# Will this change to a Trainium2 kernel pass its check?

The kernel runs 3 model parts in a row (tinystar, lstm, stablelm) on the 8 cores of one Trainium2 chip. It is written with Tile and Bass and kept as a source tree under src/, which a build step joins into one file. The check builds it, runs it in the instruction-level simulator with the race detector on, and compares the outputs with a reference. The source before the change passes.

## The change

~~~diff
--- a/src/duet.py
+++ b/src/duet.py
@@ -90,18 +90,18 @@
     def pieces(self):
         low, high, y0, y1 = (0, 1), (2, 3), list(self.outputs.y0.values()), self.outputs.y1
         return (
-            (self.second_drive, self.pump(2), self.warm(4), self.turn(9)),
-            (self.own_inputs(0), self.pump(2), self.drive(1, low + high), self.own_rows(0), self.first_rows(0), self.drive(2, low), self.decode.prepare,
-             self.turn(3), self.stored(y0[0])),
+            (self.second_drive, self.pump(2), self.drive(1, low), self.warm(2), self.turn(9)),
+            (self.own_inputs(0), self.pump(2), self.drive(1, high), self.own_rows(0), self.first_rows(0), self.drive(2, low), self.decode.prepare,
+             self.turn(3)),
             (self.pump(3), self.drive(2, high), self.drive(3, low + high), self.warm(4, 7), self.own_inputs(1), self.fold(1), self.own_inputs(2)),
-            (self.pump(2), self.turned, self.fold(2), self.qkv(0), self.qkv(1), self.rotate, self.stored(y0[1])),
+            (self.pump(2), self.turned, self.fold(2), self.qkv(0), self.qkv(1), self.rotate, self.stored(y0[0])),
             (self.own_columns, self.pump(2), self.queries, self.scores(0), self.pump(1), self.rows(0), self.new_scores, self.scores(1), self.weigh(0),
              self.rows(1)),
             (self.pump(2), self.scores(2), self.scores(3), self.rows(2), self.spread(0), self.rows(3), self.weigh(2), self.qkv(2), self.mixed(0), self.weigh(3),
-             self.spread(1), self.stored(*y0[2:4])),
+             self.spread(1), self.stored(y0[1])),
             (self.pump(3), self.mixed(1), self.spread(2), self.own_rows(3), self.spread(3), self.mixed(2), self.taken(0), self.decode.new_share, self.mixed(3),
-             self.stored(y0[4])),
-            (self.own_rows(2, 4, 5, 6), self.stored(y0[5], y1[0])),
+             self.stored(y0[2])),
+            (self.own_rows(2, 4, 5, 6), self.stored(y0[3], y1[0])),
         )
     def sends(self):
         ls, sl, out = self.ls, self.sl, self.outputs
@@ -110,16 +110,14 @@
         mixes = [lambda h=h: self.exchange.gather(sl.mixall[h][:].rearrange("p r u b -> p r (u b)"), sl.mixt[h][:].rearrange("p u b -> p (u b)"))
                  for h in range(2)]
         ahead = {2: [lambda: self.exchange.gather(sl.x[:], ls.first[:])], 7: mixes}
-        inputs = lambda i: [lambda: start.send_inputs(ls, self.exchange, i)]
-        behind = (inputs(1) + first(0), inputs(2) + first(1) + store(0), [], first(2) + store(1), first(3, 0), first(4) + store(2, 3), first(5) + store(4),
-                  self.rows_sent(1) + store(5) + [lambda i=i: out.store_rows(i, act=True) for i in range(2)])
+        behind = ([lambda: start.send_inputs(ls, self.exchange, 2)], first(0), [], first(1) + store(0), first(2, 0), first(3) + store(1), store(2),
+                  store(3) + [lambda: out.store_rows(0, act=True)])
         return [(ahead.get(n, []), b) for n, b in enumerate(behind)]
-    def rows_sent(self, *pairs):
-        return [lambda: self.exchange.to_first(*(self.outputs.rows(self.ls, i) for i in pairs))]
     def run(self, outputs):
         self.outputs = outputs
         lanes, arena, c, ls, sl, ahead = self.lanes, self.arena, self.c, self.ls, self.sl, self.ahead()
-        start.send_inputs(ls, self.exchange, 0)
+        for i in range(2):
+            start.send_inputs(ls, self.exchange, i)
         with Section(lanes, "start_state") as s:
             start.start_state(s, arena, c, ls)
             for n in (1, 2):
@@ -137,10 +135,11 @@
             output.run(lanes, arena, sl, half)
         with Section(lanes, "rows") as s:
             self.own_rows(7)(s)
-        rows = [outputs.rows(ls, *at) for at in ((2,), (3, 0), (3, 1))]
+        rows = [outputs.rows(ls, *at) for at in ((1,), (2,), (3, 0), (3, 1))]
         last = [(sl.y2all[half][part], sl.y2[half][part], lambda r, half=half, part=part: sl.y2all[half][part, r, :], range(8))
                 for half, part in enumerate((slice(0, 64), slice(64, 128)))]
-        self.exchange.to_first(*rows[:2], *last, rows[2], settle=ls.y0[:])
+        self.exchange.to_first(*rows[:3], *last, rows[3], settle=ls.y0[:])
+        outputs.store_rows(1, act=True)
         for at in ((2,), (3, 0), (3, 1)):
             outputs.store_rows(*at)
         for half in range(2):
--- a/src/lstm/config.py
+++ b/src/lstm/config.py
@@ -3,7 +3,7 @@
 FT = 6
 FIRST_I, PER = 32, 12
 IN, FORGET, CELL, OUT = range(4)
-AHEAD = (2, 4, 2)
+AHEAD = (2, 2, 4)
 def sent(n):
     i = 0
     while n >= AHEAD[i]:
--- a/src/lstm/steps.py
+++ b/src/lstm/steps.py
@@ -26,7 +26,7 @@
             piece(s)
     for send in sends[0]:
         send()
-    exchange.gather(p.state[n][:], p.send[t][:])
+    exchange.gather(p.state[n][:], p.send[t][:], hold=n == 0)
     for send in sends[1]:
         send()
 
--- a/src/outputs.py
+++ b/src/outputs.py
@@ -1,7 +1,7 @@
 from src.common.types import BF16, P
 from src.lstm.config import SEQS, STEPS
 from src.tinystar.config import D
-TOKENS = ((0, 1), (2, 3), (4,), (5,), (6,), (7,))
+TOKENS = ((0, 1), (2, 3), (4, 5), (6, 7))
 class Outputs:
     def __init__(self, nc, outs, pid):
         self.nc, self.outs, self.pid = nc, outs, pid
--- a/src/schedule.py
+++ b/src/schedule.py
@@ -4,7 +4,7 @@
 from src.common.order import Lanes
 from src.common.stream import RING, Stream
 from src.duet import Duet, Early
-from src.outputs import Outputs
+from src.outputs import TOKENS, Outputs
 from src.lstm import load as lstm_load
 from src.lstm.config import AHEAD, STEPS
 from src.lstm.plan import Plan as LstmPlan
@@ -14,7 +14,7 @@
 from src.tinystar import layers as tinystar
 from src.tinystar import load as tinystar_load
 from src.tinystar.plan import Plan as TinystarPlan
-SENDS = 2 + 2 * 2 + len(AHEAD) + STEPS + 6 + 1 + STEPS // 2 + 1 + 2 + 2 + 1
+SENDS = 2 + 2 * 2 + len(AHEAD) + STEPS + len(TOKENS) + 1 + STEPS // 2 + 1 + 2 + 2 + 1
 DMAS = RING + 5
 def all_loads(ins, c, ts, ls, sl):
     first, second = tinystar_load.loads(ins, ts, 0), tinystar_load.loads(ins, ts, 1)
~~~

## Review

The change moves sends and drives between steps in src/duet.py, alters AHEAD and adds hold to one gather. The diff's first hunk is in src/duet.py: what do the pieces and the drives touch?

~~~text
$ cat -n src/duet.py | sed -n '1,80p'
1	from src.common import norm
2	from src.common.order import Section
3	from src.common.types import Act
4	from src.common.warm import warm
5	from src.lstm import cell, project, start, steps
6	from src.lstm.config import CELL, FORGET, IN, OUT
7	from src.stablelm import attend, heads, load, output
8	class Early:
9	    def __init__(self, lanes, arena, c, ls, sl, keys, ins, vectors):
10	        self.arena, self.c, self.ls, self.sl, self.keys, self.ins, self.lane = arena, c, ls, sl, keys, ins, vectors
11	    def vectors(self, s):
12	        load.small(s, self.ins, self.sl, self.lane)
13	    def columns(self, s):
14	        load.columns(s, self.arena, self.c, self.sl, 4)
15	    def hidden(self, s):
16	        self.keys.turn(s, 20)
17	    def wait(self, s):
18	        heads.shift(s, self.arena, self.c, self.sl, 0, 4)
19	        heads.fold(s, self.sl, 0)
20	    def hand_over(self, s, ready):
21	        start.turned(s, self.arena, self.c, self.ls, ready)
22	class Duet:
23	    def __init__(self, lanes, arena, c, ls, sl, keys, stream, exchange):
24	        self.lanes, self.arena, self.c, self.ls, self.sl, self.stream, self.exchange = lanes, arena, c, ls, sl, stream, exchange
25	        self.keys, self.decode, self.own = keys, attend.Decode(lanes.nc, arena, c, sl), lanes.dma()
26	    def turn(self, n):
27	        return lambda s: self.keys.turn(s, n)
28	    def pump(self, n, behind=False):
29	        def piece(s):
30	            if behind:
31	                s.sp.wait(s.dve, s.dve.n)
32	            self.stream.pump(s, n, 2)
33	        return piece
34	    def drive(self, i, quarters, step=(0, 1)):
35	        return lambda s: cell.drive(s, self.arena, self.ls, i, quarters, step)
36	    def second_drive(self, s):
37	        self.drive(0, range(4), (1,))(s)
38	    def fold(self, n):
39	        return lambda s: heads.fold(s, self.sl, n)
40	    def warm(self, n, bank=5):
41	        def piece(s):
42	            warm(s, self.arena, bank, self.c.ident[:], self.ls.w_back[:, 0, :], n)
43	            s.done(s.pe, self.c.ident)
44	        return piece
45	    def stored(self, *tensors):
46	        return lambda s: s.hold(s.dve, s.stated + 1, *tensors)
47	    def own_inputs(self, i):
48	        return lambda s: project.own_columns(s, self.c, self.ls, s.dve, i)
49	    def own_rows(self, *steps):
50	        def piece(s):
51	            for i, n in enumerate(steps):
52	                project.rows(s, self.arena, self.c, self.ls, n, 7 - i % 2, s.dve if i % 2 else s.act)
53	        return piece
54	    def first_rows(self, n):
55	        return lambda s: project.first_rows(s, self.arena, self.ls, n, 6)
56	    def own_columns(self, s):
57	        load.own_input(s, self.c, self.sl, self.own)
58	    def qkv(self, part):
59	        return lambda s: heads.project(s, self.arena, self.c, self.sl, part)
60	    def rotate(self, s):
61	        heads.rotate(s, self.sl)
62	    def queries(self, s):
63	        heads.spread(s, self.arena, self.c, self.sl, self.decode)
64	    def new_scores(self, s):
65	        heads.new_scores(s, self.arena, self.sl)
66	    def scores(self, g):
67	        return lambda s: self.decode.scores(s, g)
68	    def rows(self, *groups):
69	        return lambda s: self.decode.rows(s, *groups)
70	    def weigh(self, g):
71	        return lambda s: self.decode.weigh(s, g)
72	    def spread(self, g):
73	        return lambda s: self.decode.spread(s, g)
74	    def mixed(self, g):
75	        return lambda s: self.decode.mix(s, g)
76	    def taken(self, half):
77	        def piece(s):
78	            self.decode.take(s, 2 * half)
79	            self.decode.take(s, 2 * half + 1)
80	        return piece
~~~

Lines 34-35 of src/duet.py hand drives to cell.drive with a step pair, and stored uses s.hold. In the rest of src/duet.py, in what order do sections, sends and input transfers stand before the change?

~~~text
$ cat -n src/duet.py | sed -n '81,155p'
81	    def total(self, half):
82	        return lambda s: self.decode.total(s, half)
83	    def turned_mix(self, half):
84	        return lambda s: self.decode.turn(s, half)
85	    def ahead(self):
86	        return {0: {FORGET: (self.warm(3),)}, 2: {FORGET: (self.own_rows(1),), IN: (self.first_rows(1),)}, 5: {FORGET: (self.weigh(1),)},
87	                7: {FORGET: (self.taken(1),), CELL: (self.total(0), self.total(1)), OUT: (self.turned_mix(0), self.turned_mix(1))}}
88	    def turned(self, s):
89	        heads.turned(s, self.arena, self.c, self.sl)
90	    def pieces(self):
91	        low, high, y0, y1 = (0, 1), (2, 3), list(self.outputs.y0.values()), self.outputs.y1
92	        return (
93	            (self.second_drive, self.pump(2), self.warm(4), self.turn(9)),
94	            (self.own_inputs(0), self.pump(2), self.drive(1, low + high), self.own_rows(0), self.first_rows(0), self.drive(2, low), self.decode.prepare,
95	             self.turn(3), self.stored(y0[0])),
96	            (self.pump(3), self.drive(2, high), self.drive(3, low + high), self.warm(4, 7), self.own_inputs(1), self.fold(1), self.own_inputs(2)),
97	            (self.pump(2), self.turned, self.fold(2), self.qkv(0), self.qkv(1), self.rotate, self.stored(y0[1])),
98	            (self.own_columns, self.pump(2), self.queries, self.scores(0), self.pump(1), self.rows(0), self.new_scores, self.scores(1), self.weigh(0),
99	             self.rows(1)),
100	            (self.pump(2), self.scores(2), self.scores(3), self.rows(2), self.spread(0), self.rows(3), self.weigh(2), self.qkv(2), self.mixed(0), self.weigh(3),
101	             self.spread(1), self.stored(*y0[2:4])),
102	            (self.pump(3), self.mixed(1), self.spread(2), self.own_rows(3), self.spread(3), self.mixed(2), self.taken(0), self.decode.new_share, self.mixed(3),
103	             self.stored(y0[4])),
104	            (self.own_rows(2, 4, 5, 6), self.stored(y0[5], y1[0])),
105	        )
106	    def sends(self):
107	        ls, sl, out = self.ls, self.sl, self.outputs
108	        first = lambda n, *rows: [lambda: self.exchange.to_first(*(out.rows(ls, i) for i in rows), kept=[out.tokens(ls, n)])]
109	        store = lambda *ns: [lambda: out.store_tokens(*ns)]
110	        mixes = [lambda h=h: self.exchange.gather(sl.mixall[h][:].rearrange("p r u b -> p r (u b)"), sl.mixt[h][:].rearrange("p u b -> p (u b)"))
111	                 for h in range(2)]
112	        ahead = {2: [lambda: self.exchange.gather(sl.x[:], ls.first[:])], 7: mixes}
113	        inputs = lambda i: [lambda: start.send_inputs(ls, self.exchange, i)]
114	        behind = (inputs(1) + first(0), inputs(2) + first(1) + store(0), [], first(2) + store(1), first(3, 0), first(4) + store(2, 3), first(5) + store(4),
115	                  self.rows_sent(1) + store(5) + [lambda i=i: out.store_rows(i, act=True) for i in range(2)])
116	        return [(ahead.get(n, []), b) for n, b in enumerate(behind)]
117	    def rows_sent(self, *pairs):
118	        return [lambda: self.exchange.to_first(*(self.outputs.rows(self.ls, i) for i in pairs))]
119	    def run(self, outputs):
120	        self.outputs = outputs
121	        lanes, arena, c, ls, sl, ahead = self.lanes, self.arena, self.c, self.ls, self.sl, self.ahead()
122	        start.send_inputs(ls, self.exchange, 0)
123	        with Section(lanes, "start_state") as s:
124	            start.start_state(s, arena, c, ls)
125	            for n in (1, 2):
126	                heads.shift(s, arena, c, sl, n, 1 + n)
127	            c.table(s, Act.Exp)
128	        for n, (pieces, sends) in enumerate(zip(self.pieces(), self.sends())):
129	            steps.run(lanes, arena, c, ls, n, self.stream, self.exchange, pieces, sends, ahead.get(n, {}))
130	            if n == 2:
131	                with Section(lanes, "statistics") as s:
132	                    heads.statistics(s, sl)
133	                norm.power(lanes, c, sl, self.exchange.cc.last_trigger)
134	                with Section(lanes, "centre") as s:
135	                    heads.centre(s, sl)
136	        for half in range(2):
137	            output.run(lanes, arena, sl, half)
138	        with Section(lanes, "rows") as s:
139	            self.own_rows(7)(s)
140	        rows = [outputs.rows(ls, *at) for at in ((2,), (3, 0), (3, 1))]
141	        last = [(sl.y2all[half][part], sl.y2[half][part], lambda r, half=half, part=part: sl.y2all[half][part, r, :], range(8))
142	                for half, part in enumerate((slice(0, 64), slice(64, 128)))]
143	        self.exchange.to_first(*rows[:2], *last, rows[2], settle=ls.y0[:])
144	        for at in ((2,), (3, 0), (3, 1)):
145	            outputs.store_rows(*at)
146	        for half in range(2):
147	            outputs.store_last(sl.y2all[half], half)
~~~

The diff adds hold to a gather in src/lstm/steps.py; src/duet.py line 5 imports that module. In the whole module, which step does n mean, and which state buffer does each step's matmul and gather use?

~~~text
$ cat -n src/lstm/steps.py | sed -n '1,60p'
1	from src.common.order import Section
2	from src.lstm import cell
3	def run(lanes, arena, c, p, n, stream, exchange, pieces, sends, ahead):
4	    i, t = divmod(n, 2)
5	    with Section(lanes, f"step{n}") as s:
6	        s.early(s.pe, arena.pairs[cell.PAIR[i]])
7	        s.early(s.act, p.gate, p.prod, arena.pairs[cell.PAIR[i]])
8	        s.early(s.dve, p.gate, p.prod, *p.cell, p.send[t])
9	        state = p.state[n - 1] if n else p.h0t
10	        if n == 0:
11	            for q in cell.ORDER:
12	                cell.back(s, arena, p, 0, 0, q, state)
13	        def add(q):
14	            for piece in ahead.get(q, ()):
15	                piece(s)
16	            if n == 0:
17	                cell.drive(s, arena, p, 0, (q,), (0,))
18	                return s.pe.n
19	            return s.pe.mark(cell.back(s, arena, p, i, t, q, state))
20	        cell.advance(s, arena, p, i, t, add)
21	        s.give(p.w_back.name, s.pe)
22	        s.done(s.pe, p.w_back, state, arena.pairs[cell.PAIR[i]])
23	        s.stated = s.dve.n - 1
24	        stream.behind(s, s.dve, s.stated)
25	        for piece in pieces:
26	            piece(s)
27	    for send in sends[0]:
28	        send()
29	    exchange.gather(p.state[n][:], p.send[t][:])
30	    for send in sends[1]:
31	        send()
~~~

The pieces at src/duet.py line 35 call cell.drive. In src/lstm/cell.py, which PSUM bank does drive i with its quarters write, and which inputs does it read?

~~~text
$ cat -n src/lstm/cell.py | sed -n '1,70p'
1	from src.common.types import P, Act, Alu
2	from src.lstm.config import CELL, FORGET, FT, IN, KT, OUT, SEQS, sent
3	PAIR = (0, 1, 0, 2)
4	ORDER = (FORGET, IN, CELL, OUT)
5	def gate(arena, i, t, q):
6	    bank = t if q in (FORGET, CELL) else 1 - t
7	    return arena.bank(2 * PAIR[i] + bank)[:, q * SEQS:(q + 1) * SEQS]
8	def inner(q):
9	    return 1.0 if q == CELL else 0.5
10	def fold(s, p):
11	    both = p.w_in[:, 0:2, :]
12	    s.dve.mark(s.lanes.nc.vector.tensor_tensor(both, both, p.w_in[:, FT:KT, :], Alu.add))
13	    s.hand(s.dve, p.w_in)
14	def drive(s, arena, p, i, quarters, steps=(0, 1)):
15	    nc = s.lanes.nc
16	    s.claim(s.pe, ("gates", PAIR[i]))
17	    for q in quarters:
18	        for t in steps:
19	            out = gate(arena, i, t, q)
20	            for k in range(FT):
21	                last = nc.tensor.matmul(out, lhsT=p.w_in[:, k, q * P:(q + 1) * P], rhs=p.inputs(2 * i + t, k), start=i > 0 and q == IN and k == 0,
22	                                        stop=False, skip_group_check=True)
23	    s.pe.mark(last)
24	    s.done(s.pe, p.w_in, *(p.xt[sent(2 * i + t)[0]] for t in steps), arena.pairs[PAIR[i]])
25	def back(s, arena, p, i, t, q, state):
26	    for k in range(KT):
27	        last = s.lanes.nc.tensor.matmul(gate(arena, i, t, q), lhsT=p.w_back[:, k, q * P:(q + 1) * P], rhs=state[:, k, :],
28	                                        start=i + t == 0 and q in (FORGET, IN) and k == 0, stop=k == KT - 1, skip_group_check=True)
29	    return last
30	def advance(s, arena, p, i, t, add):
31	    nc = s.lanes.nc
32	    old, new = p.cell[t], p.cell[1 - t]
33	    over = {CELL: FORGET, OUT: IN}
34	    read = {}
35	    for q in ORDER:
36	        if q in over:
37	            s.pe.wait(s.act, read[over[q]])
38	        s.act.wait(s.pe, add(q))
39	        read[q] = s.act.mark(nc.scalar.activation(p.gate[:, q, :], gate(arena, i, t, q), Act.Tanh, bias=p.b_gate[:, q:q + 1], scale=inner(q)))
40	        if q == IN:
41	            s.dve.wait(s.act, read[FORGET])
42	            s.dve.mark(nc.vector.scalar_tensor_tensor(p.prod[:, 1, :], p.gate[:, FORGET, :], 1.0, old[:], Alu.add, Alu.mult))
43	        if q == CELL:
44	            s.dve.wait(s.act, read[q])
45	            s.dve.mark(nc.vector.scalar_tensor_tensor(p.prod[:, 0, :], p.gate[:, IN, :], 1.0, p.gate[:, q, :], Alu.add, Alu.mult))
46	            s.dve.wait_self()
47	            summed = s.dve.mark(nc.vector.tensor_tensor(p.prod[:, 1, :], p.prod[:, 0, :], p.prod[:, 1, :], Alu.add))
48	    s.give(("gates", PAIR[i]), s.act)
49	    s.done(s.act, arena.pairs[PAIR[i]])
50	    s.act.wait(s.dve, summed)
51	    n = s.act.mark(nc.scalar.activation(p.prod[:, 0, :], p.prod[:, 1, :], Act.Tanh, scale=0.5))
52	    s.dve.wait(s.act, read[OUT])
53	    s.dve.mark(nc.vector.tensor_scalar(p.gate[:, OUT, :], p.gate[:, OUT, :], 0.5, 0.5, Alu.mult, Alu.add))
54	    s.dve.wait_self()
55	    s.dve.mark(nc.vector.tensor_scalar(new[:], p.prod[:, 1, :], 0.5, None, Alu.mult))
56	    s.dve.wait(s.act, n)
57	    s.hand(s.act, p.gate, p.prod)
58	    s.done(s.act, p.b_gate)
59	    s.dve.mark(nc.vector.tensor_tensor(p.send[t][:], p.gate[:, OUT, :], p.prod[:, 0, :], Alu.mult))
60	    s.hand(s.dve, p.send[t])
61	    s.dve.mark(nc.vector.engine_nop())
62	    s.hand(s.dve, p.gate, p.prod, *p.cell)
~~~

The diff changes AHEAD, TOKENS and SENDS and calls store_rows and send_inputs earlier or later. A grep of src for these names and for sent: which lines derive shapes or counts from them?

~~~text
$ grep -rnE 'AHEAD|sent\(|TOKENS|SENDS|\.drives?\b|send_inputs|store_rows|hold|\.first\b|own_columns' src
src/duet.py:35:        return lambda s: cell.drive(s, self.arena, self.ls, i, quarters, step)
src/duet.py:37:        self.drive(0, range(4), (1,))(s)
src/duet.py:46:        return lambda s: s.hold(s.dve, s.stated + 1, *tensors)
src/duet.py:48:        return lambda s: project.own_columns(s, self.c, self.ls, s.dve, i)
src/duet.py:56:    def own_columns(self, s):
src/duet.py:94:            (self.own_inputs(0), self.pump(2), self.drive(1, low + high), self.own_rows(0), self.first_rows(0), self.drive(2, low), self.decode.prepare,
src/duet.py:96:            (self.pump(3), self.drive(2, high), self.drive(3, low + high), self.warm(4, 7), self.own_inputs(1), self.fold(1), self.own_inputs(2)),
src/duet.py:98:            (self.own_columns, self.pump(2), self.queries, self.scores(0), self.pump(1), self.rows(0), self.new_scores, self.scores(1), self.weigh(0),
src/duet.py:112:        ahead = {2: [lambda: self.exchange.gather(sl.x[:], ls.first[:])], 7: mixes}
src/duet.py:113:        inputs = lambda i: [lambda: start.send_inputs(ls, self.exchange, i)]
src/duet.py:115:                  self.rows_sent(1) + store(5) + [lambda i=i: out.store_rows(i, act=True) for i in range(2)])
src/duet.py:117:    def rows_sent(self, *pairs):
src/duet.py:122:        start.send_inputs(ls, self.exchange, 0)
src/duet.py:145:            outputs.store_rows(*at)
src/outputs.py:4:TOKENS = ((0, 1), (2, 3), (4,), (5,), (6,), (7,))
src/outputs.py:8:        self.y0 = {cores: nc.dram_tensor(f"y0all{cores[0]}", [P, len(cores), D], BF16) for cores in TOKENS}
src/outputs.py:13:        cores = TOKENS[n]
src/outputs.py:21:            cores = TOKENS[n]
src/outputs.py:24:    def store_rows(self, i, *steps, act=False):
src/tinystar/config.py:2:TOKENS, D, HEADS, E, FFN = 1024, 768, 12, 64, 3072
src/schedule.py:9:from src.lstm.config import AHEAD, STEPS
src/schedule.py:17:SENDS = 2 + 2 * 2 + len(AHEAD) + STEPS + 6 + 1 + STEPS // 2 + 1 + 2 + 2 + 1
src/schedule.py:42:        tinystar_load.first(s, ins, c, ts, lanes.dma())
src/schedule.py:48:    with Exchange(tc, SENDS, buffers) as exchange:
src/common/order.py:50:    def hold(self, lane, n, *tensors):
src/common/exchange.py:17:    def gather(self, every, mine, pattern="R p f -> S p R f", hold=False):
src/common/exchange.py:21:        self.cc.wait_inc(sem, inc, acquire=[every], block_collective=hold)
src/lstm/config.py:6:AHEAD = (2, 4, 2)
src/lstm/config.py:7:def sent(n):
src/lstm/config.py:9:    while n >= AHEAD[i]:
src/lstm/config.py:10:        n, i = n - AHEAD[i], i + 1
src/lstm/start.py:4:from src.lstm.config import AHEAD, FIRST_I, KT, PER, SEQS
src/lstm/start.py:18:def send_inputs(p, exchange, i):
src/lstm/start.py:19:    first, n = sum(AHEAD[:i]), AHEAD[i]
src/lstm/project.py:7:def own_columns(s, c, p, lane, i):
src/lstm/project.py:23:    i, at = sent(n)
src/lstm/project.py:40:    out = p.first[part, :]
src/lstm/project.py:46:    s.hand(s.dve, p.first)
src/lstm/cell.py:24:    s.done(s.pe, p.w_in, *(p.xt[sent(2 * i + t)[0]] for t in steps), arena.pairs[PAIR[i]])
src/lstm/plan.py:3:from src.lstm.config import AHEAD, FT, HID, KT, PER, SEQS, STEPS, sent
(45 lines in all)
~~~

The grep listed users: src/common/exchange.py line 21 turns hold into block_collective, and AHEAD sizes the sends in src/lstm/start.py. Following hold into the exchange: what do gather, to_first and their waits do, and which slots and semaphores does each send take?

~~~text
$ cat -n src/common/exchange.py | sed -n '1,80p'
1	from concourse import mybir
2	from concourse.replica_groups import get_cc_xor_peer_info
3	from src.common.types import CORES, GROUPS
4	NODE = 128
5	class Exchange:
6	    def __init__(self, tc, sems, buffers):
7	        self.tc, self.used = tc, 0
8	        self.open = tc.collective(replica_groups=GROUPS, shared_outs=buffers, sems=sems)
9	    def __enter__(self):
10	        self.cc = self.open.__enter__()
11	        self.own = self.cc.sems[-1]
12	        return self
13	    def __exit__(self, *args):
14	        if args[0] is None:
15	            assert self.used + 1 == len(self.cc.sems), f"{self.used} sends"
16	        return self.open.__exit__(*args)
17	    def gather(self, every, mine, pattern="R p f -> S p R f", hold=False):
18	        sem = self.cc.sems[self.used]
19	        self.used += 1
20	        inc = self.cc.remote_dma_broadcast_einops(every, mine, remote_sem=sem, repeat=pattern)
21	        self.cc.wait_inc(sem, inc, acquire=[every], block_collective=hold)
22	    def to_peer(self, other, mine):
23	        sem = self.cc.sems[self.used]
24	        self.used += 1
25	        for arm in self.tc.SwitchCoreId([mybir.EngineType.Pool], n=NODE):
26	            peer = get_cc_xor_peer_info(arm.logical, 2)
27	            self.cc.remote_dma(other, mine, remote_sem=sem, pid=peer.peer_pid, routing_id=peer.peer_routing_id, dma_engine_mask=peer.peer_dma_mask)
28	        self.cc.wait_inc(sem, get_cc_xor_peer_info(0, 2).peer_dma_mask.bit_count(), acquire=[other])
29	    def to_first(self, *sends, kept=(), settle=None):
30	        sends = (*kept, *sends)
31	        sems = self.cc.sems[self.used:self.used + len(sends)]
32	        self.used += len(sends)
33	        peers = [get_cc_xor_peer_info(r, r) for r in range(CORES)]
34	        for arm in self.tc.SwitchCoreId([mybir.EngineType.Pool], n=NODE):
35	            r = arm.logical % CORES
36	            peer = get_cc_xor_peer_info(arm.logical, r)
37	            for sem, (every, mine, slot, cores) in zip(sems, sends):
38	                if r in cores:
39	                    own = self.own if any(mine is other[1] for other in kept) else None
40	                    self.cc.remote_dma(slot(r), mine, remote_sem=sem, pid=peer.peer_pid, routing_id=peer.peer_routing_id,
41	                                       dma_engine_mask=peer.peer_dma_mask, local_sem=own)
42	                if r == 0:
43	                    self.cc.wait_inc(sem, sum(peers[q].peer_dma_mask.bit_count() for q in cores), acquire=[every])
44	            if settle is not None:
45	                self.cc.wait_inc(self.own, peer.peer_dma_mask.bit_count(), acquire_for_writing=[settle], block_collective=True)
~~~

The grep showed src/lstm/plan.py imports AHEAD and sent, and src/lstm/start.py cuts by sum(AHEAD[:i]). A grep of src/lstm for these names and for the input tiles: how is xt allocated, and who reads it?

~~~text
$ grep -rnE 'plan.py|AHEAD|sent|xt|x_all|inputs|own|PER|first' src/lstm
src/lstm/config.py:4:FIRST_I, PER = 32, 12
src/lstm/config.py:6:AHEAD = (2, 4, 2)
src/lstm/config.py:7:def sent(n):
src/lstm/config.py:9:    while n >= AHEAD[i]:
src/lstm/config.py:10:        n, i = n - AHEAD[i], i + 1
src/lstm/start.py:4:from src.lstm.config import AHEAD, FIRST_I, KT, PER, SEQS
src/lstm/start.py:7:    for h, (lane, first, n) in enumerate(((s.act, 0, 4), (s.dve, 4, 2))):
src/lstm/start.py:10:        k = moves.turn(s, c, ps, [p.y0[:, f * P:(f + 1) * P] for f in range(first, first + n)])
src/lstm/start.py:11:        src = ps.rearrange("p (f i) -> p f i", i=P)[:, :, FIRST_I:].rearrange("p f (s b) -> p f s b", b=PER)
src/lstm/start.py:12:        moves.copy_after(s, lane, out[:, first:first + n], src, (s.pe, k))
src/lstm/start.py:18:def send_inputs(p, exchange, i):
src/lstm/start.py:19:    first, n = sum(AHEAD[:i]), AHEAD[i]
src/lstm/start.py:20:    exchange.gather(p.xt[i][:], p.xsend[:, first:first + n].rearrange("p n f b -> p (n f b)"))
src/lstm/start.py:26:    natural = lambda t: t.rearrange("p (k b r) -> p k r b", r=8, b=PER)
src/lstm/project.py:5:from src.lstm.config import FT, KT, PER, SEQS, sent
src/lstm/project.py:7:def own_columns(s, c, p, lane, i):
src/lstm/project.py:9:    src = p.xt[i][:].rearrange("p r (n f b) -> p n f r b", f=FT, b=PER)[:, :, bass.ds(c.pid % FT, 1)]
src/lstm/project.py:10:    out = p.xown[i][:].rearrange("p n (f r b) -> p n f r b", f=1, r=8)
src/lstm/project.py:12:    s.give(p.xown[i].name, lane)
src/lstm/project.py:13:    s.hand(lane, p.xown[i])
src/lstm/project.py:14:    s.done(lane, p.xt[i])
src/lstm/project.py:23:    i, at = sent(n)
src/lstm/project.py:24:    s.claim(s.pe, bank, p.xown[i].name)
src/lstm/project.py:26:        nc.tensor.matmul(ps, lhsT=p.state[n][:, k, :], rhs=p.w_own[:, k, :], start=k == 0, stop=False)
src/lstm/project.py:27:    nc.tensor.matmul(ps, lhsT=p.xown[i][:, at, :], rhs=c.ident[:], start=False, stop=False)
src/lstm/project.py:29:    s.done(s.pe, p.w_own, p.state[n], p.xown[i], p.b_out, c.ident, c.ones, arena.pairs[bank // 2])
src/lstm/project.py:35:def first_rows(s, arena, p, n, bank):
src/lstm/project.py:40:    out = p.first[part, :]
src/lstm/project.py:46:    s.hand(s.dve, p.first)
src/lstm/cell.py:2:from src.lstm.config import CELL, FORGET, FT, IN, KT, OUT, SEQS, sent
src/lstm/cell.py:21:                last = nc.tensor.matmul(out, lhsT=p.w_in[:, k, q * P:(q + 1) * P], rhs=p.inputs(2 * i + t, k), start=i > 0 and q == IN and k == 0,
src/lstm/cell.py:24:    s.done(s.pe, p.w_in, *(p.xt[sent(2 * i + t)[0]] for t in steps), arena.pairs[PAIR[i]])
src/lstm/plan.py:3:from src.lstm.config import AHEAD, FT, HID, KT, PER, SEQS, STEPS, sent
src/lstm/plan.py:5:    def inputs(self, n, k):
src/lstm/plan.py:6:        i, at = sent(n)
src/lstm/plan.py:7:        return self.xt[i][:].rearrange("p r (n f b) -> p n f r b", f=FT, b=PER)[:, at, k]
src/lstm/plan.py:10:        self.xt = [early.take(f"ls_xt{i}", [P, 8, n * FT * PER], BF16) for i, n in enumerate(AHEAD)]
src/lstm/plan.py:16:        self.xown = []
src/lstm/plan.py:17:        for i, n in enumerate(AHEAD):
src/lstm/plan.py:18:            self.xown.append(arena.place(f"ls_xown{i}", [P, n, SEQS], BF16, at))
(48 lines in all)
~~~

src/duet.py line 46 uses s.hold and steps.py uses early, give and done. In src/common/order.py, how do claim, give, done and hold order the matmuls, and what does hold do with tensors?

~~~text
$ cat -n src/common/order.py | sed -n '1,80p'
1	class Lane:
2	    def __init__(self, engine, sem):
3	        self.engine, self.sem, self.n, self.seen = engine, sem, 0, {}
4	    def mark(self, inst, by=1):
5	        inst.then_inc(self.sem, by)
6	        self.n += by
7	        return self.n
8	    def wait(self, other, n):
9	        if n > self.seen.get(other, 0):
10	            self.engine.wait_ge(other.sem, n)
11	            self.seen[other] = n
12	    def wait_self(self):
13	        self.wait(self, self.n)
14	class Lanes:
15	    def __init__(self, tc, dmas):
16	        nc = tc.nc
17	        self.tc, self.nc = tc, nc
18	        self.spare = [tc.alloc_semaphore(f"dma{i}") for i in range(dmas)]
19	        self.pe = Lane(nc.tensor, tc.alloc_semaphore("lane_pe"))
20	        self.act = Lane(nc.scalar, tc.alloc_semaphore("lane_act"))
21	        self.dve = Lane(nc.vector, tc.alloc_semaphore("lane_dve"))
22	        self.pool = Lane(nc.gpsimd, tc.alloc_semaphore("lane_pool"))
23	        self.sp = Lane(nc.sync, None)
24	        self.dmas = []
25	    def dma(self):
26	        lane = Lane(None, self.spare.pop(0))
27	        self.dmas.append(lane)
28	        return lane
29	class Section:
30	    def __init__(self, lanes, name):
31	        self.lanes, self.name, self.keys, self.credits, self.arrivals = lanes, name, {}, {}, {}
32	        self.ends, self.hands, self.banks, self.started = {}, [], {}, []
33	        self.pe, self.act, self.dve, self.pool, self.sp = lanes.pe, lanes.act, lanes.dve, lanes.pool, lanes.sp
34	    def _all(self):
35	        return [self.pe, self.act, self.dve, self.pool, self.sp, *self.lanes.dmas]
36	    def __enter__(self):
37	        for lane in self._all():
38	            lane.n, lane.seen = 0, {}
39	        self.guard = self.lanes.tc.tile_critical(name=self.name, done=self.keys)
40	        self.guard.__enter__()
41	        return self
42	    def done(self, lane, *tensors):
43	        self.banks.update({(lane, t.name): (lane.n, t) for t in tensors if t.name.startswith("banks")})
44	        self.ends.setdefault(lane, {}).update((t.name, t) for t in tensors if not t.name.startswith("banks"))
45	    def hand(self, lane, *tensors, skip=0):
46	        self.hands.append((lane, lane.n + skip, tensors))
47	    def alone(self, c, lane, *tensors):
48	        self.hand(lane, *tensors)
49	        lane.mark(lane.engine.copy(c.spark[:], c.minus_half[:]) if lane is self.act else lane.engine.engine_nop())
50	    def hold(self, lane, n, *tensors):
51	        self.hands.append((lane, n, tensors))
52	        self.early(self.sp, *tensors)
53	    def early(self, lane, *tensors):
54	        lane.engine.clobber_nop([lane.engine.lower_ap(t[:]) for t in tensors])
55	    def give(self, what, lane, n=None):
56	        self.credits.setdefault(what, []).append((lane, lane.n if n is None else n))
57	    def claim(self, lane, *what):
58	        for one in what:
59	            for other, n in self.credits.pop(one, ()):
60	                lane.wait(other, n)
61	    def arrived(self, lane, tensor):
62	        for dma, n in self.arrivals.get(tensor.name, ()):
63	            lane.wait(dma, n)
64	    def load(self, lane, out, in_, *tensors, engine=None, run=None):
65	        cap = {"max_dma_last_dim": run} if run else {}
66	        n = lane.mark((engine or self.lanes.nc.sync).dma_start(out=out, in_=in_, **cap), 16)
67	        if tensors:
68	            self.done(lane, *tensors)
69	        return n
70	    def __exit__(self, *args):
71	        if args[0] is None:
72	            for (lane, _), (n, bank) in self.banks.items():
73	                self.keys.setdefault((lane.sem, n), []).append(bank[:])
74	            for lane, n, tensors in self.hands:
75	                self.keys.setdefault((lane.sem, min(n, lane.n)), []).extend(t[:] for t in tensors)
76	            for lane in self._all():
77	                if lane.n:
78	                    self.keys.setdefault((lane.sem, lane.n), []).extend(t[:] for t in self.ends.get(lane, {}).values())
79	        return self.guard.__exit__(*args)
~~~

The exchange lines show a semaphore for every send and hold passed on as block_collective. AHEAD sets the sizes of xt in src/lstm/plan.py line 10 and those of xown in the loop at line 17. In that file, where do xt, xown, xsend and state lie, and where does the changed order of sizes move xt?

~~~text
$ cat -n src/lstm/plan.py | sed -n '1,60p'
1	from src.common.types import BF16, F32, P
2	from src.common.norm import STATS
3	from src.lstm.config import AHEAD, FT, HID, KT, PER, SEQS, STEPS, sent
4	class Plan:
5	    def inputs(self, n, k):
6	        i, at = sent(n)
7	        return self.xt[i][:].rearrange("p r (n f b) -> p n f r b", f=FT, b=PER)[:, at, k]
8	    def __init__(self, arena):
9	        early = arena.region("act", skip=3072)
10	        self.xt = [early.take(f"ls_xt{i}", [P, 8, n * FT * PER], BF16) for i, n in enumerate(AHEAD)]
11	        act = arena.region("act", skip=12 * 1024)
12	        self.state = [act.take(f"ls_state{i}", [P, KT, SEQS], BF16) for i in range(STEPS)]
13	        h0t = act.at
14	        self.h0t = act.take("ls_h0t", [P, KT, SEQS], BF16)
15	        at = h0t
16	        self.xown = []
17	        for i, n in enumerate(AHEAD):
18	            self.xown.append(arena.place(f"ls_xown{i}", [P, n, SEQS], BF16, at))
19	            at += n * SEQS * 2
20	        act = arena.region("act", skip=36 * 1024)
21	        self.send = [act.take(f"ls_send{i}", [P, SEQS], BF16) for i in range(2)]
22	        self.cell = [act.take(f"ls_cell{i}", [P, SEQS], F32) for i in range(2)]
23	        self.gate = act.take("ls_gate", [P, 4, SEQS], F32)
24	        self.prod = act.take("ls_prod", [P, 2, SEQS], F32)
25	        self.xsend = act.take("ls_xsend", [P, STEPS, FT, PER], BF16)
26	        self.y1 = [act.take(f"ls_y1{i}", [SEQS, 2, P], BF16) for i in range(3)] + [act.take(f"ls_y13{i}", [SEQS, 1, P], BF16) for i in range(2)]
27	        self.y0 = arena.region("act", skip=46080).take("y0", [P, FT * P], BF16)
28	        const = arena.region("const", skip=11 * 1024)
29	        self.w_own = const.take("ls_w_own", [P, KT, P], BF16)
30	        self.b_out = const.take("ls_b_out", [P, P], BF16)
31	        self.b_in = const.take("ls_b_in", [4, P], BF16)
32	        self.b_gate = const.take("ls_b_gate", [P, 4], F32)
33	        self.natural = const.take("ls_natural", [SEQS, SEQS], BF16)
34	        raw = arena.region("raw")
35	        self.w_in = raw.take("ls_w_in", [P, KT, 4 * P], BF16)
36	        self.w_back = raw.take("ls_w_back", [P, KT, 4 * P], BF16)
37	        keys = arena.region("keys", skip=60 * 1024 + P)
38	        self.h0 = [keys.take(f"ls_h0{i}", [SEQS, HID // 2], BF16) for i in range(2)]
39	        late = arena.region("ring", skip=62 * 1024)
40	        self.c0 = late.take("ls_c0", [SEQS, P], BF16)
41	        self.first = late.take("ls_first", [P, P // 2 + STATS], F32)
42	    def rows(self, n):
43	        return (self.y1[n // 2], n % 2) if n < STEPS - 2 else (self.y1[n - 3], 0)
~~~

The grep in src shows src/schedule.py opens the exchange with SENDS and buffers at line 48. Which tiles are shared buffers there, and what stands before Duet.run?

~~~text
$ cat -n src/schedule.py | sed -n '14,90p'
14	from src.tinystar import layers as tinystar
15	from src.tinystar import load as tinystar_load
16	from src.tinystar.plan import Plan as TinystarPlan
17	SENDS = 2 + 2 * 2 + len(AHEAD) + STEPS + 6 + 1 + STEPS // 2 + 1 + 2 + 2 + 1
18	DMAS = RING + 5
19	def all_loads(ins, c, ts, ls, sl):
20	    first, second = tinystar_load.loads(ins, ts, 0), tinystar_load.loads(ins, ts, 1)
21	    keys = stablelm_load.cache(sl.raw, ins["stablelm_k_past"])
22	    values = stablelm_load.cache(sl.values, ins["stablelm_v_past"])
23	    w_q, w_k, w_v, w_o = stablelm_load.weights(ins, sl)
24	    slots = ts.slots.tensors
25	    for i, load in enumerate(values[12:]):
26	        load.over(sl.keys[i])
27	    for i, slot in ((0, 1), (2, 2), (4, 3), (6, 4)):
28	        for load in values[i:i + 2]:
29	            load.over(slots[slot])
30	    w_back, w_in, h0a, h0b, c0, b_in, b_out, w_own = lstm_load.loads(ins, c, ls)
31	    for slot, loads in ((0, w_q), (5, w_k), (6, (c0, *w_v))):
32	        for load in loads:
33	            load.over(slots[slot])
34	    return [*first, *second[:3], w_back, w_in, h0a, h0b, b_in, b_out, w_own, *second[3:], c0, *w_k, *keys[:12], *w_q, *keys[12:15], *w_v,
35	            *values[:2], keys[15], *values[2:], *w_o]
36	def run(tc, ins, outs):
37	    nc = tc.nc
38	    arena, lanes = Arena(nc), Lanes(tc, DMAS)
39	    ts, ls, sl = TinystarPlan(arena), LstmPlan(arena), StablelmPlan(arena)
40	    stream = Stream(lanes)
41	    def first(s, c):
42	        tinystar_load.first(s, ins, c, ts, lanes.dma())
43	    c = Consts(lanes, arena, first, (*ts.rows, ls.b_out, sl.bias))
44	    outputs = Outputs(nc, outs, c.pid)
45	    stream.add(all_loads(ins, c, ts, ls, sl))
46	    keys, vectors = Keys(sl), [lanes.dma() for _ in range(2)]
47	    buffers = [*(t[:] for t in (*ts.kvall, *ts.htx, ts.partx, *ls.xt, *ls.state, sl.x, *sl.mixall, *sl.y2all)), *outputs.buffers()]
48	    with Exchange(tc, SENDS, buffers) as exchange:
49	        tinystar.run(lanes, arena, c, ts, stream, exchange, ins, vectors, ls.y0, Early(lanes, arena, c, ls, sl, keys, ins, vectors[1]))
50	        Duet(lanes, arena, c, ls, sl, keys, stream, exchange).run(outputs)
~~~

src/common/exchange.py line 21 passes block_collective to the library, whose meaning decides the order on the queue. A grep of lib for it: where does the library name it?

~~~text
$ grep -rnE block_collective lib/concourse
(library or docs, not printed)
~~~

src/lstm/plan.py keeps xt at 3072 with a skip of 12*1024 for state, and block_collective makes Pool execute the wait. Step 0 now drives into pair 1, and xt[1] is sent before start_state. A grep of src: which tiles of other plans are taken in region act, and does turn take a bank?

~~~text
$ grep -rnE 'region\("act"|[^.](act|early)\.take\(f?"[^l]|place\(f?"[^l]|class Keys|def turn|arena\.bank\(' src
src/duet.py:26:    def turn(self, n):
src/duet.py:83:    def turned_mix(self, half):
src/duet.py:88:    def turned(self, s):
src/tinystar/start.py:31:    gap = arena.region("act", skip=36 * 1024).take("gap", [P, 2 * P], F32)
src/tinystar/project.py:36:    out = arena.bank(0)[:, 0:P]
src/tinystar/project.py:46:        out = arena.bank(bank)[:, 0:P]
src/tinystar/plan.py:6:        act = arena.region("act")
src/tinystar/plan.py:7:        self.x = [act.take(f"ts_x{name}", [P, D], BF16) for name in ("h", "l")]
src/tinystar/plan.py:8:        self.kvall = [act.take("ts_kvall0", [P, 8, P], BF16)]
src/tinystar/plan.py:10:        self.wkv = [act.take("ts_wkv0", [P, KT, P], BF16)]
src/tinystar/plan.py:11:        act = arena.region("act", skip=12 * 1024)
src/tinystar/plan.py:12:        self.kvall.append(act.take("ts_kvall1", [P, 8, P], BF16))
src/tinystar/plan.py:14:        self.wkv.append(act.take("ts_wkv1", [P, KT, P], BF16))
src/tinystar/plan.py:15:        self.xn = act.take("ts_xn", [P, D], BF16)
src/tinystar/plan.py:16:        self.ht = act.take("ts_ht", [P, KT, P], BF16)
src/tinystar/plan.py:17:        self.qt = act.take("ts_qt", [P, GROUPS, 512], BF16)
src/tinystar/plan.py:18:        self.kt = act.take("ts_kt", [P, JT, P], BF16)
src/tinystar/plan.py:19:        self.kv = act.take("ts_kv", [P, P], BF16)
src/tinystar/plan.py:20:        self.vrow = act.take("ts_vrow", [P, JT, P], BF16)
src/tinystar/plan.py:21:        self.vt = act.take("ts_vt", [P, JT, E + 2], BF16)
src/tinystar/plan.py:22:        self.st = act.take("ts_st", [P, 2, 6], F32)
src/tinystar/plan.py:23:        self.mv = act.take("ts_mv", [P, 2], F32)
src/tinystar/plan.py:24:        self.rstd = act.take("ts_rstd", [P, 1], F32)
src/tinystar/plan.py:25:        self.top = act.take("ts_top", [P, 12], BF16)
src/tinystar/plan.py:27:        self.pt = [act.take(f"ts_pt{i}", [P, 512], BF16) for i in range(4)]
src/tinystar/plan.py:28:        self.htx = [arena.place(f"ts_htx{l}", [P, KT, P], BF16, at) for l, at in enumerate(wkv)]
src/tinystar/plan.py:29:        self.part, self.partx = (arena.place(f"ts_{name}", [P, D], BF16, pt + at) for name, at in (("part", 0), ("partx", 2048)))
src/tinystar/plan.py:30:        self.inv = act.take("ts_inv", [P, 4], F32)
src/tinystar/plan.py:31:        self.quotient = act.take("ts_quotient", [P, 4, E], BF16)
src/tinystar/plan.py:32:        self.mix = act.take("ts_mix", [P, KT, P], BF16)
src/tinystar/plan.py:33:        self.x32 = act.take("ts_x32", [P, D], F32)
src/tinystar/plan.py:34:        self.hid = act.take("ts_hid", [P, 2, UT, P], BF16)
src/tinystar/plan.py:35:        self.tokens = arena.region("act", skip=37 * 1024).take("ts_tokens", [P, D], BF16)
src/tinystar/plan.py:38:        late = arena.region("act", skip=43904)
src/tinystar/ffn.py:16:    return arena.bank(2 + h)[:, 0:PARTS[h].stop - PARTS[h].start]
src/tinystar/ffn.py:57:                last = nc.tensor.matmul(arena.bank(bank)[:, i * P:(i + 1) * P], lhsT=w[:, k, :], rhs=ht[:, k, :], start=k == 0, stop=k == KT - 1)
src/tinystar/ffn.py:64:            counts[side, t] = s.act.mark(nc.scalar.activation(p.hid[:, side, t, :], arena.bank(bank)[:, i * P:(i + 1) * P], Act.Gelu_apprx_tanh,
src/tinystar/ffn.py:68:        out = arena.bank(6 + h)[:, 0:cols.stop - cols.start]
src/tinystar/attend.py:44:            out = self.arena.bank(bank + b // 4)
src/tinystar/attend.py:50:        ps = self.arena.bank(bank, 2 if m > 1 else 1)
(96 lines in all)
~~~

The grep answered the first half for tinystar alone: region act holds its x at 0, kvall0 from 3072, and kvall1, wkv1 and further tiles from 12*1024. It cut off at 40 of 96 lines, so stablelm's tiles in region act and whether keys.turn takes a bank were not shown and stay open, as does the library text on block_collective.

## Verdict

1. The change makes AHEAD (2, 2, 4), sends xt[0] and xt[1] before start_state and xt[2] behind step 0, drives low quarters of pair 1 in step 0, and merges token sends.
2. Placement: plan.py line 10 gives n*1152 bytes each: 3072-5376, 5376-7680, 7680-12288. The end is 12*1024, where state begins. xown still totals 1536 bytes, the size of h0t.
3. Inputs: sent maps steps 2, 3 to xt[1] and 4 to 7 to xt[2]; cell.py line 24 names those tiles. xt[1] leaves before step 0 and xt[2] before step 1, so no wait points forward.
4. Gates: IN carries start and lies in low, in both banks; high follows in step 1 without start. Whether turn(9), between them, takes a bank was not read: open, likely none in pair 1.
5. Remote writes: kvall0, wkv0 and htx0 of the first layer likely are the old tenants, likely finished before any peer's second-layer share. xt[2] now follows a Pool wait for state[0], likely replacing the wait through step 1.
6. That wait follows the core's own send, so no cycle is seen; the library text stays unread.
7. Semaphores: SENDS falls from 34 to 32, matching two fewer token sends; the send of rows 1 only moves. Each stored piece follows its send.
8. The remote overwrite weighs most and likely comes out ordered.

Forecast: passes.

## The check

~~~text
tile_stack_tinystar_lstm_stablelm.py: 35 modules, 1835 lines
Relative error of output 0 in the simulator: 4.566e-03
Relative error of output 1 in the simulator: 4.889e-03
Relative error of output 2 in the simulator: 6.002e-03
1 passed
~~~

## What the pass rests on

The changed kernel passed, with SENDS counts and banks not refuted. The earlier grep pointed to lib/concourse/open_sends.py line 656, whose message names a wait with block_collective. The lines around that message:

~~~text
$ cat -n lib/concourse/open_sends.py | sed -n '590,668p'
(library or docs, not printed)
~~~

The earlier grep also pointed to lib/concourse/tile.py lines 607 to 806 for block_collective. The wait's description and code there: what does a wait executed on Pool hold back?

~~~text
$ cat -n lib/concourse/tile.py | sed -n '730,808p'
(library or docs, not printed)
~~~

For a wait on one of the block's own semaphores, those lines of lib/concourse/tile.py say that with block_collective=True Pool executes it, and whatever the same collective sends, signals or waits for after it is not issued until the semaphore has reached its count. A grep of src/stablelm/plan.py: which of its tiles lie in region act between 7680 and 12288, where ls_xt2 now lies?

~~~text
$ grep -rnE 'region\(|\.take\(|\.place\(' src/stablelm/plan.py
8:        const = arena.region("const", skip=14 * KB + 512)
9:        self.rows = const.take("sl_rows", [2 * KT, P], BF16)
10:        self.gain = const.take("sl_gain", [P, KT], F32)
11:        self.shift = const.take("sl_shift", [P, KT], BF16)
12:        self.shifted = const.take("sl_shifted", [P, 6], F32)
13:        self.bias = const.take("sl_bias", [P, 3 * OWN], BF16)
14:        self.cs16 = const.take("sl_cs16", [P, 4, ROT], BF16)
15:        self.cs = const.take("sl_cs", [P, 4, ROT], F32)
16:        self.stack = const.take("sl_stack", [P, OWN // HEADS], BF16)
17:        self.place = const.take("sl_place", [P, PER], F32)
18:        self.quarter = const.take("sl_quarter", [P, GROUPS], F32)
19:        self.w = [arena.region("ring", skip=skip * KB).take(f"sl_w{n}", [P, KT, OWN], BF16) for n, skip in (("q", 0), ("k", 45), ("v", 54))]
20:        self.w_o = arena.region("ring", skip=45 * KB).take("sl_w_o", [P, KT, OWN], BF16)
21:        keys = arena.region("keys")
22:        self.keys = [keys.take(f"sl_k{i}", [P, CHUNK, P, 2], BF16) for i in range(BATCH // CHUNK)]
23:        keys = arena.region("keys", skip=P)
24:        self.raw = [keys.take(f"sl_raw{i}", [P, CHUNK, RUN], BF16) for i in range(BATCH // CHUNK)]
26:        self.values = [arena.region(name, skip=skip).take(f"sl_v{i}", [P, CHUNK, RUN], BF16) for i, (name, skip) in enumerate(places)]
27:        early = arena.region("act")
28:        self.x = early.take("sl_x", [P, 8, P // 2 + STATS], F32)
29:        self.xown = early.take("sl_xown", [P, OWN], BF16)
30:        self.mv = early.take("sl_mv", [P, 2], F32)
31:        self.rstd = early.take("sl_rstd", [P, 1], F32)
32:        self.stat = early.take("sl_stat", [P, 8, GROUPS], F32)
33:        early = arena.region("act", skip=26112)
34:        self.ht = early.take("sl_ht", [P, KT // 2, P], BF16)
35:        self.m1 = early.take("sl_m1", [P, HEADS, P], BF16)
36:        self.mix32 = early.take("sl_mix32", [P, OWN], F32)
37:        early = arena.region("act", skip=26112 + 4 * KB)
38:        self.qkv = early.take("sl_qkv", [P, 3 * OWN], F32)
39:        self.rot = early.take("sl_rot", [P, 2, 8 * 2 * ROT], F32)
40:        self.qd = early.take("sl_qd", [P, OWN], BF16)
41:        self.qx = early.take("sl_qx", [P, 2, HEADS, BATCH], BF16)
42:        assert early.at <= arena.region("act", skip=36 * KB).at
43:        late = arena.region("act", skip=7 * KB)
44:        self.y2all = [late.take(f"sl_y2all{i}", [P, 8, OWN], BF16) for i in range(2)]
45:        self.xn = arena.region("act", skip=43904).take("sl_xn", [P, HALF], BF16)
46:        dead = arena.region("const", skip=2 * KB)
47:        self.scores = dead.take("sl_scores", [P, GROUPS, P], F32)
48:        self.back = dead.take("sl_back", [P, GROUPS, P], BF16)
(50 lines in all)
~~~

The grep answered that sl.x and its neighbours start at the base of region act and y2all at 7 KB, and no printed line shows a reader of ls_xt2's bytes in step 0, so hold stays unproven. This try asks whether the order that step 0 needs is that xt[1] is sent before the section that reads it.

The changed pieces run drive(1, low) in step 0, where cell.py line 21 reads p.xt[1] through inputs(2, k) and inputs(3, k). The loop ahead of start_state sends xt[1] before that section is traced, so its wait_inc, with acquire of xt[1], makes the matmuls wait for the arrivals. With that send moved behind step 0, ahead of xt[2], the count of sends stays equal but the matmuls have no arrival to follow and should read bytes at 5376 of region act that another tensor wrote last.

~~~diff
--- a/src/duet.py
+++ b/src/duet.py
@@ -110,13 +110,13 @@
         mixes = [lambda h=h: self.exchange.gather(sl.mixall[h][:].rearrange("p r u b -> p r (u b)"), sl.mixt[h][:].rearrange("p u b -> p (u b)"))
                  for h in range(2)]
         ahead = {2: [lambda: self.exchange.gather(sl.x[:], ls.first[:])], 7: mixes}
-        behind = ([lambda: start.send_inputs(ls, self.exchange, 2)], first(0), [], first(1) + store(0), first(2, 0), first(3) + store(1), store(2),
+        behind = ([lambda i=i: start.send_inputs(ls, self.exchange, i) for i in (1, 2)], first(0), [], first(1) + store(0), first(2, 0), first(3) + store(1), store(2),
                   store(3) + [lambda: out.store_rows(0, act=True)])
         return [(ahead.get(n, []), b) for n, b in enumerate(behind)]
     def run(self, outputs):
         self.outputs = outputs
         lanes, arena, c, ls, sl, ahead = self.lanes, self.arena, self.c, self.ls, self.sl, self.ahead()
-        for i in range(2):
+        for i in range(1):
             start.send_inputs(ls, self.exchange, i)
         with Section(lanes, "start_state") as s:
             start.start_state(s, arena, c, ls)
~~~

Bad read: the build likely succeeds, and the simulator should then stop at a matmul of step 0 whose operand ls_xt1 is uninitialized or holds bytes last written through another tensor.

~~~text
tile_stack_tinystar_lstm_stablelm.py: 35 modules, 1835 lines
E   concourse.bass_interp.WorkerFailure: Worker process crashed during simulation: 1 (exit code 1), 2 (exit code 1), 3 (exit code 1), 4 (exit code 1), 6 (exit code 1), 7 (exit code 1), 8 (exit code 1)
E   Worker 1 raised RuntimeError: Attempt to read data for sbuf tensor timed_kernel/ls_xt1_145 (id: 58) accessed memory that's potentially conflicting with
E     - timed_kernel/ts_htx0_115 (debug: Some(OpDebugInfo(OpDebugInfoData { op_name: None, tensorizer_id: None, filename: Some("tile_stack_tinystar_lstm_stablelm.py"), lineno: Some(40), bass_funcname: Some("common_arena__Arena.place"), kernel_name: Some("test_tile_stack_tinystar_lstm_stablelm:timed_kernel"), 
E    [len(self.mem_ids) = 195]
E   caused by RuntimeError: in instruction I-3090: OpDebugInfo(OpDebugInfoData { op_name: None, tensorizer_id: None, filename: Some("tile_stack_tinystar_lstm_stablelm.py"), lineno: Some(360), bass_funcname: Some("lstm_cell__drive"), kernel_name: Some("test_tile_stack_tinystar_lstm_stablelm:timed_kernel"), 
E   (The other workers' errors are in this exception's `raised`, and on stderr.)
1 failed
~~~

## Why

The changed kernel passes with drive(1, low) in step 0, where src/lstm/cell.py line 21 reads ls_xt1 through inputs. Duet.run in src/duet.py sends xt[1] before start_state, and the wait_inc in gather names that tile in acquire, so those reads follow its arrivals. The try traced this send behind step 0; worker 1 then raised in lstm_cell__drive, reading ls_xt1 over bytes potentially conflicting with ts_htx0. The runs do not isolate hold=n == 0, the earlier send of xt[2], the merged TOKENS or the moved row sends; for these there is the pass alone. In these runs the kernel held where each input tile's send was traced ahead of the first section that drives from it, and failed where the send of ls_xt1 was traced behind that section.

Read before the verdict: src/duet.py:1-80, src/duet.py:81-155, src/lstm/steps.py:1-60, src/lstm/cell.py:1-70, src/common/exchange.py:1-80, src/common/order.py:1-80, src/lstm/plan.py:1-60, src/schedule.py:14-90.
